# Will this change to a Trainium2 kernel pass its check?

The kernel runs 3 model parts in a row (bitnet, griffin, tinyllama) on the 8 cores of one Trainium2 chip. It is written with Tile and Bass and kept as a source tree under src/, which a build step joins into one file. The check builds it, runs it in the instruction-level simulator with the race detector on, and compares the outputs with a reference. The source before the change passes.

## The change

~~~diff
--- a/src/common/stream.py
+++ b/src/common/stream.py
@@ -18,8 +18,8 @@
         self.gate = Line(f.tc, "gate")
         self.turn = 0
         self.fine = False
-    def issue(self, s, loads, after=None, engine=None, share=WIDE):
-        engine = engine or self.f.nc.sync
+    def issue(self, s, loads, after=None, engine=None, share=WIDE, depth=None):
+        engine, flying = engine or self.f.nc.sync, []
         if after and loads:
             engine.wait_ge(after[0].sem, after[1])
         for tensor, parts in loads:
@@ -28,7 +28,10 @@
             if line.at:
                 engine.wait_ge(line.sem, line.at)
             for out, src in (piece for part in parts for piece in self.pieces(*part, share)):
-                line.up(engine.dma_start(out=out, in_=src), 16)
+                if depth and len(flying) == depth:
+                    earlier, count = flying.pop(0)
+                    engine.wait_ge(earlier.sem, count)
+                flying.append((line, line.up(engine.dma_start(out=out, in_=src), 16)))
             s.finish(line, line.at, tensor)
     def pieces(self, out, src, share):
         if not self.fine or len(out.shape) != 3 or out.shape[0] < 64:
@@ -38,10 +41,10 @@
         cuts = max(1, row // share) if count == rows else 1
         spans, width = [slice(rows * k // count, rows * (k + 1) // count) for k in range(count)], out.shape[2] // cuts
         return [(out[:, span, width * c : width * (c + 1)], src[:, span, width * c : width * (c + 1)]) for span in spans for c in range(cuts)]
-    def load(self, name, loads, engine=None, behind=(), share=WIDE):
+    def load(self, name, loads, engine=None, behind=(), share=WIDE, depth=None):
         with section(self.f, name) as s:
             if behind:
                 sp = self.f.nc.sync
                 s.finish(self.gate, self.gate.up(sp.keepalive_nop([sp.lower_ap(t[:]) for t in behind])), *behind)
-            self.issue(s, loads, engine=engine, share=share)
+            self.issue(s, loads, engine=engine, share=share, depth=depth)
 
--- a/src/griffin/gate_up.py
+++ b/src/griffin/gate_up.py
@@ -11,19 +11,19 @@
         for h in (0, 1):
             for j in (0, 1):
                 bank_of(f, g, w, h, j, 0)
-            normed = norm(f, g, s, h)
-            s.finish(f.pe, f.pe.at, (g.zG0, g.zG1)[h][0])
+            s.finish(f.pe, f.pe.up(bank_of(f, g, w, 1, 0, 1)) if h else f.pe.at + 1, (g.zG0, g.zG1)[h][0])
+        ready = f.pe.at
+        normed = [norm(f, g, s, h) for h in (1, 0)][-1]
         load(f, CURVES)
         f.nc.vector.wait_ge(f.act.sem, normed)
         for h, j in ((1, 0), (1, 1), (0, 0)):
-            finish(f, g, w, s, h, j)
+            finish(f, g, w, s, h, j, ready if (h, j) == (1, 0) else f.pe.up(bank_of(f, g, w, h, j, 1)))
         s.finish(f.pe, f.pe.at, f.banks[BANKS[0][1]])
 def last(f, g, w):
     with section(f, "griffin_gate_last") as s:
-        finish(f, g, w, s, 0, 1)
+        finish(f, g, w, s, 0, 1, f.pe.up(bank_of(f, g, w, 0, 1, 1)))
         load(f, LOGS)
-def finish(f, g, w, s, h, j):
-    ready = f.pe.up(bank_of(f, g, w, h, j, 1))
+def finish(f, g, w, s, h, j, ready):
     leave(f, g, s, h, j, ready)
     s.finish(f.pe, ready, (g.zG0, g.zG1)[h][1], w.wmg0, w.wmu0, w.wmg1, w.wmu1)
 def bank_of(f, g, w, h, j, far):
--- a/src/schedule.py
+++ b/src/schedule.py
@@ -82,7 +82,7 @@
         down.parts(f, b, w)
         shares(wire, (b.sum0, down.sources(b, 0)), (b.sum1, down.sources(b, 1)))
         late = griffin_loads.gate_r(f, gw) + griffin_loads.gate_i(f, gw) + griffin_loads.out(f, gw) + griffin_hidden[2:]
-        f.stream.load("griffin_weights", late + griffin_loads.down(f, gw), behind=[b.sum1], share=THIN)
+        f.stream.load("griffin_weights", late + griffin_loads.down(f, gw), behind=[b.sum1], share=HALF, depth=3)
         down.sums(f, b, g)
         halves(wire, (g.xG0, g.xG1), (g.z0, g.z1), "s0 h0 s1 s2 h1", squares=(g.statsx, g.row))
     down.keep_rest(f, b)
@@ -118,7 +118,7 @@
         griffin_mix_out.squares(f, g, 1)
         halves(wire, (g.zG0, g.zG1), (g.zz0, g.zz1), "s0 h0 s1 s2 h1", squares=(g.statsz, g.row))
     keys, values = tiny_loads.past(f, e)
-    f.stream.load("behind_z1", [keys] + tiny_loads.queries(f, tw), behind=g.zG0)
+    f.stream.load("keys_queries", [keys] + tiny_loads.queries(f, tw), share=HALF, depth=3)
     warm.wait(f, "z1", 2)
     back, rows = f.place("bitnet_back", hand_back.PLAN), hand_back.landing(f)
     own, last = f.place("griffin_back", griffin_back.PLAN), griffin_back.landing(f)
~~~

## Review

The diff adds a depth argument to Stream.issue and Stream.load, reorders bank_of in griffin/gate_up.py and drops behind=g.zG0 from a load in schedule.py. Starting from the first hunk: which lines and semaphores do the loads of src/common/stream.py take?

~~~text
$ cat -n src/common/stream.py | sed -n '1,50p'
1	from concourse import bass
2	from src.common.lines import Line, section
3	RING = 8
4	WIDE = 16384
5	HALF = 8192
6	THIN = 4096
7	def near_far(f, t, src, view, cols=slice(None), out=slice(None)):
8	    half, parts = src.shape[0] // 2, []
9	    for other in (False, True):
10	        rows = src[bass.ds(f.ids.die(f.nc.sync, other) * half, half), cols]
11	        n = t.shape[1] // 2
12	        parts.append((t[:, n * other : n * (other + 1), out], view(rows)))
13	    return (t, parts)
14	class Stream:
15	    def __init__(self, f):
16	        self.f = f
17	        self.ring = [Line(f.tc, f"load{i}") for i in range(RING)]
18	        self.gate = Line(f.tc, "gate")
19	        self.turn = 0
20	        self.fine = False
21	    def issue(self, s, loads, after=None, engine=None, share=WIDE):
22	        engine = engine or self.f.nc.sync
23	        if after and loads:
24	            engine.wait_ge(after[0].sem, after[1])
25	        for tensor, parts in loads:
26	            line = self.ring[self.turn % RING]
27	            self.turn += 1
28	            if line.at:
29	                engine.wait_ge(line.sem, line.at)
30	            for out, src in (piece for part in parts for piece in self.pieces(*part, share)):
31	                line.up(engine.dma_start(out=out, in_=src), 16)
32	            s.finish(line, line.at, tensor)
33	    def pieces(self, out, src, share):
34	        if not self.fine or len(out.shape) != 3 or out.shape[0] < 64:
35	            return [(out, src)]
36	        rows, row = out.shape[1], out.shape[0] // 16 * out.shape[2] * 2
37	        count = min(rows, max(1, round(rows * row / share)))
38	        cuts = max(1, row // share) if count == rows else 1
39	        spans, width = [slice(rows * k // count, rows * (k + 1) // count) for k in range(count)], out.shape[2] // cuts
40	        return [(out[:, span, width * c : width * (c + 1)], src[:, span, width * c : width * (c + 1)]) for span in spans for c in range(cuts)]
41	    def load(self, name, loads, engine=None, behind=(), share=WIDE):
42	        with section(self.f, name) as s:
43	            if behind:
44	                sp = self.f.nc.sync
45	                s.finish(self.gate, self.gate.up(sp.keepalive_nop([sp.lower_ap(t[:]) for t in behind])), *behind)
46	            self.issue(s, loads, engine=engine, share=share)
~~~

The lines show a ring of 8 Lines, one per tensor (lines 26-31): every piece of a tensor raises the same semaphore by 16, and the old waits at line 29 ask for the full count of the earlier tensor. From the import at line 2: what does Line.up return?

~~~text
$ cat -n src/common/lines.py | sed -n '1,60p'
1	from contextlib import contextmanager
2	class Line:
3	    def __init__(self, tc, name):
4	        self.sem, self.at = tc.alloc_semaphore(name), 0
5	    def up(self, inst, by=1):
6	        inst.then_inc(self.sem, by)
7	        self.at += by
8	        return self.at
9	class Section:
10	    def __init__(self):
11	        self.done = {}
12	    def finish(self, line, value, *tensors):
13	        self.done.setdefault((line.sem, value), []).extend(t[:] for t in tensors)
14	@contextmanager
15	def section(f, name):
16	    lines = f.engines + f.stream.ring + [f.stream.gate]
17	    for line in lines:
18	        line.at = 0
19	    s = Section()
20	    with f.tc.tile_critical(name=name, done=s.done):
21	        yield s
22	        for line in lines:
23	            if line.at:
24	                s.done.setdefault((line.sem, line.at), [])
~~~

Line.up returns the running total (lines 5-8), so for any piece but the last of its tensor the new wait asks for a partial total on a semaphore that later pieces of the same tensor also raise; section() restarts the totals at lines 16-18. Hazards named: that partial wait, SP blocking, the dropped behind=g.zG0, and the reordered PE banks. From wait_ge in the diff: where do lib/ files say how a wait between increments in flight is judged?

~~~text
$ grep -rnE '(?i)semaphore.{0,20}race|race.{0,40}sem|ambiguous|sem.{0,60}race' lib/concourse
(library or docs, not printed)
~~~

From the schedule.py hunks: what stands around the two loads that now pass depth=3?

~~~text
$ cat -n src/schedule.py | sed -n '60,139p'
60	        f.stream.load("bitnet_gate", hidden, share=HALF)
61	        f.stream.load("bitnet_lower", lower, share=THIN)
62	        spare = (f.consts.zero[:16, :8], m.spare)
63	        wire.hops([Piece((m.kvG, m.kvG), m.kv[:], place=lambda t, r, far: t[:], senders=SOURCES, spare=spare, local=True)], [(1, 0)])
64	        attend.step(f, m, w)
65	        wire.hops(heads[:1], [(1, 0), (2, 0)])
66	        attend.last_two(f, m)
67	        wire.hops(heads[1:], [(1, 0), (1, 1), (2, 0), (2, 1)])
68	        f.ids.read(f.nc.tensor)
69	        mix_out.early(f, m, w, 0)
70	        lift.turn_own(f, m)
71	        vectors.turn(f, False)
72	        prepare.taps(f, g)
73	        warm.wait(f, "mix1", 3)
74	        mix_out.early(f, m, w, 1)
75	        warm.wait(f, "mix2", 2)
76	        mix_out.last(f, m, b, w)
77	        exchange(wire, (b.zG0, b.zG1, b.zG2), (b.z0, b.z1, b.z2), squares=(b.stats, b.row))
78	    f.stream.load("behind_z", griffin_loads.branches(f, gw) + griffin_hidden[:2], behind=b.zG2[:1])
79	    warm.wait(f, "z", 8)
80	    with gather(f, spreads=[g.xG0, g.xG1, (g.statsx, g.statsx)], shares=[b.sum0, b.sum1], hops=2) as wire:
81	        gate_up.run(f, b, w)
82	        down.parts(f, b, w)
83	        shares(wire, (b.sum0, down.sources(b, 0)), (b.sum1, down.sources(b, 1)))
84	        late = griffin_loads.gate_r(f, gw) + griffin_loads.gate_i(f, gw) + griffin_loads.out(f, gw) + griffin_hidden[2:]
85	        f.stream.load("griffin_weights", late + griffin_loads.down(f, gw), behind=[b.sum1], share=THIN)
86	        down.sums(f, b, g)
87	        halves(wire, (g.xG0, g.xG1), (g.z0, g.z1), "s0 h0 s1 s2 h1", squares=(g.statsx, g.row))
88	    down.keep_rest(f, b)
89	    prepare.run(f, g)
90	def shared_head(m):
91	    half = lambda x, r: x[..., TOKENS_HALF * (r % 2) : TOKENS_HALF * (r % 2 + 1)]
92	    return Piece(m.mixG2, m.mix2[:], place=lambda t, r, far: half(t[:, r % 4 // 2], r), part=half)
93	def exchange(wire, landings, sources, squares, small=False, **more):
94	    pieces = [Piece(landing, source[:], small=small) for landing, source in zip(landings, sources)]
95	    order = [(1, i) for i in range(len(pieces) + 1)] + [(2, i) for i in range(len(pieces)) if not small]
96	    wire.hops(pieces + [row(*squares)], order, **more)
97	def halves(wire, landings, sources, order, squares=None):
98	    pieces = [Piece(landing, source[:]) for landing, source in zip(landings, sources)] + ([row(*squares)] if squares else [])
99	    wire.hops(pieces, [("sh".index(step[0]) + 1, int(step[1])) for step in order.split()])
100	def shares(wire, *sums):
101	    order = [(die, i) for i in range(len(sums)) for die in (0, 1)]
102	    wire.hops([Share(*one) for one in sums], order)
103	def griffin(f, b, bw, g, w, e, t, tw):
104	    with gather(f, spreads=[g.uG0, g.uG1]) as wire:
105	        branches.run(f, g, w)
106	        halves(wire, (g.uG0, g.uG1), (g.u0, g.u1), "s0 h0 s1 h1")
107	        warm.wait(f, "u", 3, bank=2)
108	    with gather(f, spreads=[g.mG0, g.mG1, g.zG0, g.zG1, (g.statsz, g.statsz)], hops=2) as wire:
109	        gates.run(f, g, w)
110	        halves(wire, (g.mG0, g.mG1), (g.m0, g.m1), "s0 h0 s1 h1")
111	        f.ids.read(f.nc.scalar)
112	        down.rest_parts(f, b, bw, range(4), (5, 6, 1, 2))
113	        griffin_mix_out.run(f, g, w, b.y, 0)
114	        down.rest_parts(f, b, bw, range(4, 7), (7, 4, 5))
115	        griffin_mix_out.squares(f, g, 0)
116	        griffin_mix_out.run(f, g, w, b.y, 1)
117	        down.rest_parts(f, b, bw, range(7, 8), (6,))
118	        griffin_mix_out.squares(f, g, 1)
119	        halves(wire, (g.zG0, g.zG1), (g.zz0, g.zz1), "s0 h0 s1 s2 h1", squares=(g.statsz, g.row))
120	    keys, values = tiny_loads.past(f, e)
121	    f.stream.load("behind_z1", [keys] + tiny_loads.queries(f, tw), behind=g.zG0)
122	    warm.wait(f, "z1", 2)
123	    back, rows = f.place("bitnet_back", hand_back.PLAN), hand_back.landing(f)
124	    own, last = f.place("griffin_back", griffin_back.PLAN), griffin_back.landing(f)
125	    with gather(f, spreads=[t.xG, (e.stats, e.stats)], shares=[g.sum1, g.sum0, b.sum2], home=[rows[:], last[128:, :]], hops=5) as wire:
126	        shares(wire, (b.sum2, down.sources(b, 2)))
127	        griffin_gate_up.run(f, g, w)
128	        griffin_down.parts(f, g, w, 1)
129	        shares(wire, (g.sum1, griffin_down.sources(g, 1)))
130	        f.stream.load("behind_sum1", tiny_loads.keys_values(f, tw) + [values], behind=[g.sum1], share=HALF)
131	        griffin_gate_up.last(f, g, w)
132	        tiny_prepare.rotation(f, t)
133	        griffin_down.parts(f, g, w, 0)
134	        shares(wire, (g.sum0, griffin_down.sources(g, 0)))
135	        down.rest_sums(f, b)
136	        griffin_down.second(f, g, e)
137	        exchange(wire, (t.xG,), (e.z,), squares=(e.stats, e.row), small=True, settle=True)
138	        hand_back.turn(f, b, back)
139	        griffin_back.turn(f, g, own, 1)
~~~

The schedule shows both depth=3 loads (85, 121) but not where fine is set. The lib/ search pointed to lib/concourse/bass_interp.py:2868, which names a race-detector replay, and gave no rule for partial waits. From pieces() line 34: where in src/ are fine, griffin_weights and the stream's loads set?

~~~text
$ grep -rnE '\.fine\b|stream\.(load|issue)|def (gate_r|gate_i|out|down|past|queries|keys_values|branches)\b|depth' src
src/griffin/loads.py:6:def branches(f, w):
src/griffin/loads.py:9:def gate_r(f, w):
src/griffin/loads.py:11:def gate_i(f, w):
src/griffin/loads.py:13:def out(f, w):
src/griffin/loads.py:18:def down(f, w):
src/schedule.py:42:    f.stream.load("bitnet_tokens", bitnet_loads.tokens(f, m), engine=f.nc.scalar)
src/schedule.py:43:    f.stream.load("bitnet_first", [vectors.first_load(f)])
src/schedule.py:46:    f.stream.load("bitnet_tables", bitnet_loads.tables(f, m), engine=f.nc.scalar)
src/schedule.py:52:    f.stream.load("bitnet_heads", bitnet_loads.heads(f, w))
src/schedule.py:55:    f.stream.fine = True
src/schedule.py:60:        f.stream.load("bitnet_gate", hidden, share=HALF)
src/schedule.py:61:        f.stream.load("bitnet_lower", lower, share=THIN)
src/schedule.py:78:    f.stream.load("behind_z", griffin_loads.branches(f, gw) + griffin_hidden[:2], behind=b.zG2[:1])
src/schedule.py:85:        f.stream.load("griffin_weights", late + griffin_loads.down(f, gw), behind=[b.sum1], share=THIN)
src/schedule.py:121:    f.stream.load("behind_z1", [keys] + tiny_loads.queries(f, tw), behind=g.zG0)
src/schedule.py:130:        f.stream.load("behind_sum1", tiny_loads.keys_values(f, tw) + [values], behind=[g.sum1], share=HALF)
src/schedule.py:148:    f.stream.load("behind_x3", tiny_loads.out(f, w), behind=t.xG)
src/common/stream.py:20:        self.fine = False
src/common/stream.py:34:        if not self.fine or len(out.shape) != 3 or out.shape[0] < 64:
src/tinyllama/loads.py:3:def past(f, t):
src/tinyllama/loads.py:5:def keys_values(f, w):
src/tinyllama/loads.py:10:def queries(f, w):
src/tinyllama/loads.py:18:def out(f, w):
src/bitnet/attend.py:23:def keys_values(m, head):
src/bitnet/attend.py:83:        f.stream.issue(s, rides, share=HALF)
~~~

From the new engine.wait_ge(earlier.sem, count) in the diff: where do the pages say what a wait below the total of several DMAs in flight proves or how it is reported?

~~~text
$ grep -rnE '(?i)semaphore.*(dma|race|increment)|dma.*semaphore|16 (queues|engines|incr)' docs
(library or docs, not printed)
~~~

fine becomes True at src/schedule.py:55, before both depth=3 loads, so pieces() may split there. The docs search pointed to docs/trainium-docs/engines/05-dma-engines.md:131-156, on ring order and on how the SDMA engines post increments separately. From line 31 of stream.py, which raises by 16: is a partial count proof that the first piece has landed?

~~~text
$ cat -n docs/trainium-docs/engines/05-dma-engines.md | sed -n '129,170p'
(library or docs, not printed)
~~~

The grep located functions of src/griffin/loads.py at lines 6-18, four of which the lines src/schedule.py:84-85 call, but it showed no shapes. From that call: how many parts does each tensor of griffin_weights have?

~~~text
$ cat -n src/griffin/loads.py | sed -n '1,30p'
1	from src.common.stream import near_far
2	def piece(f, t, name, j, count):
3	    return near_far(f, t, f.ins[name], lambda rows: rows.rearrange("(r j p) c -> j p r c", j=count, p=128)[j])
4	def pieces(f, tensors, name):
5	    return [piece(f, t, name, j, len(tensors)) for j, t in enumerate(tensors)]
6	def branches(f, w):
7	    u, y = pieces(f, (w.wu0, w.wu1), "griffin_w_u"), pieces(f, (w.wy0, w.wy1), "griffin_w_y")
8	    return [u[0], y[0], u[1], y[1]]
9	def gate_r(f, w):
10	    return pieces(f, (w.wr0, w.wr1), "griffin_w_r")
11	def gate_i(f, w):
12	    return pieces(f, (w.wi0, w.wi1), "griffin_w_i")
13	def out(f, w):
14	    return pieces(f, (w.wo0, w.wo1), "griffin_w_o")
15	def hidden(f, w):
16	    g, u = pieces(f, (w.wmg0, w.wmg1), "griffin_w_mgate"), pieces(f, (w.wmu0, w.wmu1), "griffin_w_mup")
17	    return [g[0], u[0], g[1], u[1]]
18	def down(f, w):
19	    src, cut = f.ins["griffin_w_mdown"], lambda x: x.rearrange("p (a c) -> p a c", c=512)
20	    return [(t, [(cut(t[:, :]), cut(src[128 * k : 128 * (k + 1), :]))]) for k, t in enumerate((w.wmd0, w.wmd1, w.wmd2, w.wmd3))]
~~~

The docs lines 147-152 say that two DMAs in flight on one semaphore can together fill an intermediate count, so a partial total proves nothing of the first piece. near_far (stream.py:7-13) gives two parts per tensor, and griffin/loads.py:3 uses it. From those tile names and tiny_loads: what shapes and places have the tensors of both depth=3 loads?

~~~text
$ grep -rnE '\bwr0|\bwi0|\bwmg0|\bwmd0|zG0|\bkeys\b|wq[0-9]*\b|griffin_w_r\b' src
src/griffin/gates.py:15:                opened = f.pe.up(feed(f, r, (w.wr0, w.wr1), landing, far, first=not far, last=bool(far)))
src/griffin/gates.py:16:                fed = f.pe.up(feed(f, i, (w.wi0, w.wi1), landing, far, first=not far, last=bool(far)))
src/griffin/gates.py:19:        s.finish(f.pe, fed, w.wr0, w.wi0, w.wr1, w.wi1)
src/griffin/down.py:13:    hids, weights = ((g.hid00, g.hid01), (g.hid10, g.hid11))[h], (w.wmd0, w.wmd1, w.wmd2, w.wmd3)
src/griffin/loads.py:10:    return pieces(f, (w.wr0, w.wr1), "griffin_w_r")
src/griffin/loads.py:12:    return pieces(f, (w.wi0, w.wi1), "griffin_w_i")
src/griffin/loads.py:16:    g, u = pieces(f, (w.wmg0, w.wmg1), "griffin_w_mgate"), pieces(f, (w.wmu0, w.wmu1), "griffin_w_mup")
src/griffin/loads.py:20:    return [(t, [(cut(t[:, :]), cut(src[128 * k : 128 * (k + 1), :]))]) for k, t in enumerate((w.wmd0, w.wmd1, w.wmd2, w.wmd3))]
src/griffin/gate_up.py:15:            s.finish(f.pe, f.pe.at, (g.zG0, g.zG1)[h][0])
src/griffin/gate_up.py:28:    s.finish(f.pe, ready, (g.zG0, g.zG1)[h][1], w.wmg0, w.wmu0, w.wmg1, w.wmu1)
src/griffin/gate_up.py:31:    for i, weights in enumerate(((w.wmg0, w.wmg1), (w.wmu0, w.wmu1))):
src/griffin/gate_up.py:33:        inst = feed(f, outputs, weights, (g.zG0, g.zG1)[h], far, first=not far, last=bool(far))
src/schedule.py:57:    with gather(f, spreads=[m.mixG0, m.mixG1, m.mixG2, b.zG0, b.zG1, b.zG2, (b.stats, b.stats)], hops=4, spares=[m.spare[:]], local=[m.kvG]) as wire:
src/schedule.py:77:        exchange(wire, (b.zG0, b.zG1, b.zG2), (b.z0, b.z1, b.z2), squares=(b.stats, b.row))
src/schedule.py:108:    with gather(f, spreads=[g.mG0, g.mG1, g.zG0, g.zG1, (g.statsz, g.statsz)], hops=2) as wire:
src/schedule.py:119:        halves(wire, (g.zG0, g.zG1), (g.zz0, g.zz1), "s0 h0 s1 s2 h1", squares=(g.statsz, g.row))
src/schedule.py:120:    keys, values = tiny_loads.past(f, e)
src/schedule.py:121:    f.stream.load("behind_z1", [keys] + tiny_loads.queries(f, tw), behind=g.zG0)
src/tinyllama/plan.py:37:    "wq0": ("last", 0, [128, 8, 512]),
src/tinyllama/plan.py:38:    "wq1": ("last", 8192, [128, 8, 512]),
src/tinyllama/loads.py:12:    for other, t in enumerate((w.wq0, w.wq1)):
src/tinyllama/attend.py:31:                keys = t.k2[:] if slot is None else t.kT[:, 2 * g + a, slot]
src/tinyllama/attend.py:32:                nc.tensor.matmul(out[32 * q : 32 * q + 32], lhsT=t.q[:, g, 32 * a : 32 * a + 32], rhs=keys, start=a == 0, stop=a == 1 and slot is not None)
src/tinyllama/attend.py:41:            out, keys = (first, second)[j // 3][:, j % 3, :], 128 if j < 5 else OWN
src/tinyllama/attend.py:42:            inst = nc.tensor.transpose(out[:keys, at : at + rows], p[:rows, 128 * j : 128 * j + keys], eye[:rows, :rows])
src/tinyllama/qkv.py:10:    outputs += [(f.banks[0][:, TOKENS * j : TOKENS * (j + 1)], (w.wq0, w.wq1), j) for j in range(4)]
src/tinyllama/qkv.py:19:        s.finish(f.pe, f.pe.at, w.wq0, w.wq1, w.wkv, *t.xG, t.stats, c.ones32)
src/bitnet/plan.py:47:    **landing("zG0", "stem", 0, [128, 4, 320]),
src/bitnet/plan.py:72:    WEIGHTS[f"wq{_i}"] = ("front", 10240 + 5120 * _i, [128, 10, 256])
src/bitnet/loads.py:29:    for i, t in enumerate((w.wq0, w.wq1)):
src/bitnet/attend.py:16:    bank, wq = f.banks[4 + head % 2], (w.wq0, w.wq1) if head < 2 else (w.wqs,)
src/bitnet/attend.py:18:        lhsT = wq[k // 10][:, k % 10, 128 * head : 128 * (head + 1)] if head < 2 else w.wqs[:, k, :]
src/bitnet/attend.py:21:    s.finish(f.pe, n, *wq, m.hT, bank)
src/bitnet/attend.py:28:        keys = t0 + n
src/bitnet/attend.py:29:        nc.tensor.matmul(out, lhsT=q[:, t0 : t0 + n], rhs=features(kv)[:, :keys], start=True, stop=False)
src/bitnet/attend.py:30:        inst = nc.tensor.matmul(out[:, t0:keys], lhsT=f.consts.ident[:n, :n], rhs=f.consts.causal[:n, :n], start=False, stop=True)
src/bitnet/gate_up.py:11:    t, z = (((w.wg0, w.wu0), b.zG0), ((w.wg1, w.wu1), b.zG1), ((w.wg2, w.wu2), b.zG2))[piece]
src/bitnet/gate_up.py:34:        s.finish(f.pe, ready, w.wg0, w.wu0, w.wg1, w.wu1, w.wg2, w.wu2, *b.zG0, *b.zG1, *b.zG2)
~~~

The docs lines settle the hardware meaning but not what the check reports. The first lib/ search pointed to lib/concourse/bass_interp.py:2868, on the race-detector replay before the semaphore increment. From there: where does the simulator judge a wait whose value lies below what DMAs in flight may add?

~~~text
$ grep -rnE '(?i)(in.flight|unordered|concurrent|ambigu|different).{0,80}(increment|semaphore)|SemaphoreRace|sem(aphore)?_race|race_detector' lib/concourse
(library or docs, not printed)
~~~

Plan lines 37-38 of src/tinyllama/plan.py give wq0 and wq1 the shape [128, 8, 512], and lib/concourse/race_detector.pyi:42 names a SemaphoreRace kind; both greps left open how queries() cuts wq0. From src/tinyllama/loads.py:10-12: is each wq tile one part or several?

~~~text
$ cat -n src/tinyllama/loads.py | sed -n '1,24p'
1	from concourse import bass
2	from src.common.stream import near_far
3	def past(f, t):
4	    return [(x, [(x[:], f.ins[f"tinyllama_{n}_past"][:, 0].rearrange("b (p j) e -> p b (j e)", j=5))]) for n, x in (("k", t.k), ("v", t.runs))]
5	def keys_values(f, w):
6	    parts = []
7	    for i, name in enumerate(("tinyllama_w_k", "tinyllama_w_v")):
8	        parts += near_far(f, w.wkv, f.ins[name], chunks, out=slice(64 * i, 64 * i + 64))[1]
9	    return [(w.wkv, parts)]
10	def queries(f, w):
11	    src, loads = f.ins["tinyllama_w_q"], []
12	    for other, t in enumerate((w.wq0, w.wq1)):
13	        rows = src[bass.ds(f.ids.die(f.nc.sync, bool(other)) * 1024, 1024), :]
14	        loads.append((t, [(t[:], chunks(rows))]))
15	    return loads
16	def chunks(rows):
17	    return rows.rearrange("(k p) c -> p k c", p=128)
18	def out(f, w):
19	    return [near_far(f, w.wo, f.ins["tinyllama_w_o"], chunks)]
~~~

The same grep showed src/griffin/gate_up.py finishing halves of zG0 and zG1 at lines 15 and 28, while the placement of those tiles stays unread. From the gate_up hunk: does the new order of bank_of and norm leave every count reachable and every bank apart?

~~~text
$ cat -n src/griffin/gate_up.py | sed -n '1,65p'
1	from concourse import mybir
2	from src.common.lines import section
3	from src.common.norm import inverse_root, spread
4	from src.common.tables import CURVES, LOGS, load
5	from src.griffin.config import WIDTH
6	from src.griffin.feed import feed, pair, side_by_side, twice
7	ACT, OP = mybir.ActivationFunctionType, mybir.AluOpType
8	BANKS, NORM = ((4, 5), (6, 7)), (0, 3)
9	def run(f, g, w):
10	    with section(f, "griffin_gate") as s:
11	        for h in (0, 1):
12	            for j in (0, 1):
13	                bank_of(f, g, w, h, j, 0)
14	            normed = norm(f, g, s, h)
15	            s.finish(f.pe, f.pe.at, (g.zG0, g.zG1)[h][0])
16	        load(f, CURVES)
17	        f.nc.vector.wait_ge(f.act.sem, normed)
18	        for h, j in ((1, 0), (1, 1), (0, 0)):
19	            finish(f, g, w, s, h, j)
20	        s.finish(f.pe, f.pe.at, f.banks[BANKS[0][1]])
21	def last(f, g, w):
22	    with section(f, "griffin_gate_last") as s:
23	        finish(f, g, w, s, 0, 1)
24	        load(f, LOGS)
25	def finish(f, g, w, s, h, j):
26	    ready = f.pe.up(bank_of(f, g, w, h, j, 1))
27	    leave(f, g, s, h, j, ready)
28	    s.finish(f.pe, ready, (g.zG0, g.zG1)[h][1], w.wmg0, w.wmu0, w.wmg1, w.wmu1)
29	def bank_of(f, g, w, h, j, far):
30	    bank = f.banks[BANKS[h][j]]
31	    for i, weights in enumerate(((w.wmg0, w.wmg1), (w.wmu0, w.wmu1))):
32	        outputs = [(bank[:, 256 * i + 128 * k : 256 * i + 128 * (k + 1)], 2 * j + k, i == k == 0) for k in (0, 1)]
33	        inst = feed(f, outputs, weights, (g.zG0, g.zG1)[h], far, first=not far, last=bool(far))
34	    return inst
35	def norm(f, g, s, h):
36	    bank, rbc = f.banks[NORM[h]], (g.rbc0, g.rbc1)[h]
37	    summed = spread(f, bank[:, :128], g.statsz, 128 * h)
38	    f.nc.scalar.wait_ge(f.pe.sem, summed)
39	    normed = inverse_root(f, rbc[:], bank[:, :128], WIDTH)
40	    s.finish(f.pe, summed, g.statsz, f.consts.ones32)
41	    s.finish(f.act, normed, bank, f.consts.eps)
42	    return normed
43	def leave(f, g, s, h, j, ready):
44	    nc, bank, rbc = f.nc, f.banks[BANKS[h][j]], (g.rbc0, g.rbc1)[h]
45	    t, gel, v = ((g.t0, g.gel0, g.v0), (g.t1, g.gel1, g.v1))[j]
46	    out = ((g.hid00, g.hid01), (g.hid10, g.hid11))[h][j]
47	    nc.vector.wait_ge(f.pe.sem, ready)
48	    at = f.dve.up(nc.vector.tensor_tensor(out=t[:], in0=pair(bank), in1=twice(rbc), op=OP.mult))
49	    nc.scalar.wait_ge(f.dve.sem, at)
50	    n = f.act.up(nc.scalar.activation(out=gel[:], in_=t[:], func=ACT.Gelu_apprx_tanh))
51	    at = f.dve.up(nc.vector.tensor_tensor(out=v[:], in0=pair(bank, 256), in1=twice(rbc), op=OP.mult))
52	    nc.vector.wait_ge(f.dve.sem, at)
53	    nc.vector.wait_ge(f.act.sem, n)
54	    at = f.dve.up(nc.vector.tensor_tensor(out=out[:], in0=gel[:], in1=v[:], op=OP.mult))
55	    s.finish(f.act, n, t)
56	    s.finish(f.dve, at, out, t, gel, v, rbc, bank)
~~~

src/tinyllama/loads.py:12-14 shows wq0 and wq1 as one part each; feed() and the tile placements stay unread. Does the check report the partial wait on the ring semaphore that stream.py would now set?

## Verdict

1. The change paces DMA issue: with depth=3, SP waits for the running total of a piece three back. Before, the ring wait asked for everything issued so far in the section on that Line (stream.py:28-29), with nothing later in flight on it.
2. All pieces of a tensor raise one semaphore by 16 (stream.py:30-31, lines.py:5-8). fine is True from schedule.py:55. For wq0, [128, 8, 512] (tinyllama/plan.py:37) in one part (tinyllama/loads.py:14), row is 128 // 16 * 512 * 2 = 8192, and share HALF = 8192 gives 8 pieces (stream.py:36-38).
3. Before piece 4, SP waits for 16 while pieces 1, 2 and 3 may all be in flight on that semaphore. Each DMA posts its increments engine by engine, so pieces 2 and 3 can help to reach 16 (05-dma-engines.md:147-152). Different increments can meet the wait. This weighs most and should fire; griffin_weights likely has the same fault earlier.
4. SP blocking: each new wait names DMAs already issued, so it closes no cycle by itself.
5. PE counts: ready is 1, raised by bank_of(1, 0, 1), and the zG0 value of at + 1 is the same 1. Norm totals follow in program order (gate_up.py:35-42). The far banks stay those of gate_up.py:8. feed() is unread, so this is weighed as open, likely harmless.
6. Dropping behind=g.zG0 leaves placement order to Tile; who shares memory with wq0 and the keys was not read, so it stays open.

Forecast: semaphore race.

## The check

~~~text
tile_stack_bitnet_griffin_tinyllama.py: 45 modules, 1918 lines
E   concourse.bass_interp.WorkerRaceCondition: Worker process crashed during simulation: 1 (exit code 1), 2 (exit code 1), 3 (exit code 1), 4 (exit code 1)
E   Worker 1 raised bass_rust.SemaphoreRace: SP (I-38768) waits for semaphore $105 load0 >= 256, which can be met by SP (I-9724) (incremented it to 256) and also by SP (I-9726) (incremented it to 288): on hardware the wait may pass after either.
E   (The other workers' errors are in this exception's `raised`, and on stderr.)
1 failed
~~~

## Finding the cause

The check ends in a SemaphoreRace: SP waits for load0 >= 256 while increments to 256 and to 288 can both meet it, which fits a partial total of one ring Line. A cure likely spreads pieces over several Lines. From s.finish in stream.py: where does lib/concourse/tile.py describe done=, for a tensor under several semaphores?

~~~text
$ grep -rnE '\bdone\b' lib/concourse/tile.py
(library or docs, not printed)
~~~

The message shows load0 already at 288, and fewer Lines would carry more increments each. From then_inc in lines.py: what upper limit do the libraries put on a semaphore value?

~~~text
$ grep -rnE '(?i)(max.{0,12}sem(aphore)?_?.{0,8}val|sem.{0,20}(overflow|65535|32767|0x7fff|exceeds))' lib/concourse
(nothing)
~~~

The changed schedule also drops behind=g.zG0, which put a nop of SP on g.zG0 ahead of these loads (stream.py:43-45). From that hunk: where are the plans for the last, keys and griffin landing tiles placed?

~~~text
$ grep -rnE 'f\.place\(|\.place\b|"zG[01]"|"wr0"|"wmd|"w[rio]|"wm|"last"' src
src/griffin/plan.py:10:    "statsz": ("last", 16384, [8, 256], F32),
src/griffin/plan.py:11:    "row": ("last", 18432, [1, 256], F32),
src/griffin/plan.py:15:        f"m{_h}": ("work", 512 * _h, [128, 2, 128]),
src/griffin/plan.py:16:        f"zz{_h}": ("work", 1024 + 512 * _h, [128, 2, 128]),
src/griffin/plan.py:17:        f"sq{_h}": ("work", 3840 + 512 * _h, [128, 2, 128]),
src/griffin/plan.py:18:        f"z{_h}": ("work", 4864 + 512 * _h, [128, 2, 128]),
src/griffin/plan.py:19:        f"yy{_h}": ("work", 4864 + 512 * _h, [128, 2, 128]),
src/griffin/plan.py:20:        f"rbc{_h}": ("work", 5888 + 512 * _h, [128, 128], F32),
src/griffin/plan.py:24:        f"x1{_h}": ("work", 11840 + 1024 * _h, [128, 2, 128], F32),
src/griffin/plan.py:29:        f"feed{_h}": ("wide", 16384 + 1024 * _h, [128, 2, 128], F32),
src/griffin/plan.py:30:        f"trail{_h}": ("wide", 18432 + 1024 * _h, [128, 2, 128], F32),
src/griffin/plan.py:33:        **landing(f"mG{_h}", "wide", 4096 * _h, [128, 4, 2, 128]),
src/griffin/plan.py:36:    PLAN[f"sum{_h}"] = ("wide", 4096 * _h, [128, 8, 256])
src/griffin/plan.py:42:        PLAN[f"hid{_h}{_j}"] = ("work", (3072, 0, 2048, 2560)[2 * _h + _j], [128, 2, 128])
src/griffin/plan.py:44:    "wu": ("last", 0, 2, 256),
src/griffin/plan.py:45:    "wy": ("last", 8192, 2, 256),
src/griffin/plan.py:46:    "wr": ("stem", 19968, 2, 256),
src/griffin/plan.py:47:    "wi": ("stem", 0, 2, 256),
src/griffin/plan.py:48:    "wo": ("stem", 8192, 2, 256),
src/griffin/plan.py:49:    "wmg": ("front", 0, 2, 512),
src/griffin/plan.py:50:    "wmu": ("front", 16384, 2, 512),
src/griffin/plan.py:54:    WEIGHTS[f"wmd{_k}"] = ("side", 4096 * _k, [128, 2048])
src/griffin/hand_back.py:3:PLAN = {"own0": ("work", 6912, [128, 256]), "own1": ("work", 7424, [128, 256])}
src/schedule.py:32:    m, b, w = f.place("front", FRONT), f.place("back", BACK), f.place("bitnet_w", WEIGHTS)
src/schedule.py:33:    g, gw = f.place("griffin", GRIFFIN), f.place("griffin_w", GRIFFIN_WEIGHTS)
src/schedule.py:34:    e, t, tw = f.place("early", EARLY), f.place("late", LATE), f.place("tinyllama_w", TINYLLAMA_WEIGHTS)
src/schedule.py:35:    f.vectors = f.place("vector", vectors.PLAN)
src/schedule.py:123:    back, rows = f.place("bitnet_back", hand_back.PLAN), hand_back.landing(f)
src/schedule.py:124:    own, last = f.place("griffin_back", griffin_back.PLAN), griffin_back.landing(f)
src/schedule.py:141:        home += [(lambda r: griffin_back.place(last, 1, r), own.own1[:])]
src/schedule.py:158:        wire.hops((), (), home=[(lambda r: griffin_back.place(last, 0, r), own.own0[:])], filled=[last[:128, :]])
src/common/arena.py:8:    "work": 14336,
src/common/arena.py:9:    "wide": 21120,
src/common/arena.py:14:    "last": 21184,
src/common/arena.py:36:        return Places({name: self.place(f"{prefix}_{name}", *row) for name, row in table.items()})
src/common/consts.py:18:    c = f.consts = f.place("const", PLAN)
src/common/exchange.py:72:        (self.near, self.far), self.source, self.place, self.part = landing, source, place, part
src/common/exchange.py:78:        return self.place(self.far if far else self.near, r, far) if r in self.senders else self.spare[1][:, r]
src/tinyllama/plan.py:4:    "row": ("last", 19648, [1, 48], F32),
src/tinyllama/plan.py:7:    "sq": ("last", 19456, [128, 2, 48]),
(74 lines in all)
~~~

The grep in lib/concourse/tile.py gave nothing on done= of tile_critical, and the limit search in lib/ printed nothing; the plan lines put wu at last 0 and wy at last 8192, where wq0 and wq1 also lie. From section() in lines.py: where do the pages define done= and several conditions on one tensor?

~~~text
$ grep -rnE 'done=|tile_critical' docs/trainium-docs/programming-models/02-tile.md
(library or docs, not printed)
~~~

From the SemaphoreRace text: what does check.log add on the instructions of SP, I-38768, I-9724 and I-9726?

~~~text
$ grep -rnE 'SemaphoreRace|load[0-7]|I-38768|stream.py|schedule.py' check.log
29:bass_rust.SemaphoreRace: SP (I-38768) waits for semaphore $105 load0 >= 256, which can be met by SP (I-9724) (incremented it to 256) and also by SP (I-9726) (incremented it to 288): on hardware the wait may pass after either.
43:bass_rust.SemaphoreRace: SP (I-38768) waits for semaphore $105 load0 >= 256, which can be met by SP (I-9724) (incremented it to 256) and also by SP (I-9726) (incremented it to 288): on hardware the wait may pass after either.
57:bass_rust.SemaphoreRace: SP (I-38768) waits for semaphore $105 load0 >= 256, which can be met by SP (I-9724) (incremented it to 256) and also by SP (I-9726) (incremented it to 288): on hardware the wait may pass after either.
71:bass_rust.SemaphoreRace: SP (I-38768) waits for semaphore $105 load0 >= 256, which can be met by SP (I-9724) (incremented it to 256) and also by SP (I-9726) (incremented it to 288): on hardware the wait may pass after either.
86:E   Worker 1 raised bass_rust.SemaphoreRace: SP (I-38768) waits for semaphore $105 load0 >= 256, which can be met by SP (I-9724) (incremented it to 256) and also by SP (I-9726) (incremented it to 288): on hardware the wait may pass after either.
~~~

The plan listing gave rows of src/griffin/plan.py without the helper that expands wr and wmg. From its lines 44-54: what shapes do those tiles get?

~~~text
$ cat -n src/griffin/plan.py | sed -n '40,60p'
40	        PLAN[f"{_n}{_h}"] = ("tail", 15360 + 1024 * (3 * _h + _i), [128, 2, 128], F32)
41	    for _j in (0, 1):
42	        PLAN[f"hid{_h}{_j}"] = ("work", (3072, 0, 2048, 2560)[2 * _h + _j], [128, 2, 128])
43	WEIGHTS = {
44	    "wu": ("last", 0, 2, 256),
45	    "wy": ("last", 8192, 2, 256),
46	    "wr": ("stem", 19968, 2, 256),
47	    "wi": ("stem", 0, 2, 256),
48	    "wo": ("stem", 8192, 2, 256),
49	    "wmg": ("front", 0, 2, 512),
50	    "wmu": ("front", 16384, 2, 512),
51	}
52	WEIGHTS = {f"{n}{j}": (zone, at + 16 * cols * j, [128, 8, cols]) for n, (zone, at, count, cols) in WEIGHTS.items() for j in range(count)}
53	for _k in range(4):
54	    WEIGHTS[f"wmd{_k}"] = ("side", 4096 * _k, [128, 2048])
~~~

docs/trainium-docs/programming-models/02-tile.md:147 says that a tile under several keys counts as finished once all are reached, and that values restart at a section's entry; the plan makes wr tiles [128, 8, 256]. From section() at lines.py:16-24: what must hold for two sections in turn that use one semaphore?

~~~text
$ cat -n docs/trainium-docs/programming-models/02-tile.md | sed -n '134,170p'
(library or docs, not printed)
~~~

For a semaphore listed under done=, 02-tile.md:157 has Tile hold a section's increments back until the section before it has reached its count; line 147 lets sections share a semaphore and allows one tile under several keys. That leaves the partial total within one section as the fault. Does rotating pieces over depth Lines, each awaited whole before reuse, remove it while at most depth pieces stay in flight?

The message names an SP wait for load0 >= 256 that the increments to 256 and to 288 can both meet. In Stream.issue each tensor has one Line, and each of its pieces raises that semaphore by 16 (src/common/stream.py, lines.py:5-8). With depth=3 the added engine.wait_ge(earlier.sem, count) waits for the total of one piece while later pieces of the same tensor, on the same semaphore, are in flight. The engines of a DMA post their increments separately, so later pieces can fill the count before the earlier piece has landed. Before the change the ring wait asked for everything issued so far in the section on that Line (line 29 of the source before the change). The added wait on a partial total, with the pieces in flight on one Line, set it off.

~~~diff
--- a/src/common/stream.py
+++ b/src/common/stream.py
@@ -19,20 +19,27 @@
         self.turn = 0
         self.fine = False
     def issue(self, s, loads, after=None, engine=None, share=WIDE, depth=None):
-        engine, flying = engine or self.f.nc.sync, []
+        engine, sent = engine or self.f.nc.sync, 0
+        lanes = [self.ring[(self.turn + k) % RING] for k in range(depth or 0)]
+        self.turn += len(lanes)
         if after and loads:
             engine.wait_ge(after[0].sem, after[1])
         for tensor, parts in loads:
-            line = self.ring[self.turn % RING]
-            self.turn += 1
-            if line.at:
-                engine.wait_ge(line.sem, line.at)
+            used = {}
+            if not depth:
+                line = self.ring[self.turn % RING]
+                self.turn += 1
+                if line.at:
+                    engine.wait_ge(line.sem, line.at)
             for out, src in (piece for part in parts for piece in self.pieces(*part, share)):
-                if depth and len(flying) == depth:
-                    earlier, count = flying.pop(0)
-                    engine.wait_ge(earlier.sem, count)
-                flying.append((line, line.up(engine.dma_start(out=out, in_=src), 16)))
-            s.finish(line, line.at, tensor)
+                if depth:
+                    line = lanes[sent % depth]
+                    sent += 1
+                    if line.at:
+                        engine.wait_ge(line.sem, line.at)
+                used[line] = line.up(engine.dma_start(out=out, in_=src), 16)
+            for line, at in used.items():
+                s.finish(line, at, tensor)
     def pieces(self, out, src, share):
         if not self.fine or len(out.shape) != 3 or out.shape[0] < 64:
             return [(out, src)]
~~~

The SemaphoreRace on load0 should go away, since each Line carries at most one unfinished piece whenever SP waits on it, and each tensor is finished at the last total of every Line it used. The check likely passes; the unread feed() and the new PE order are the remaining risk.

~~~text
tile_stack_bitnet_griffin_tinyllama.py: 45 modules, 1925 lines
Relative error of output 0 in the simulator: 6.164e-03
Relative error of output 1 in the simulator: 7.808e-03
Relative error of output 2 in the simulator: 7.855e-03
1 passed
~~~

The fix was run again with one part left out at a time (lines of the changed kernel):
- src/common/stream.py:22: needed; without it: E   NameError: name 'lanes' is not defined
- src/common/stream.py:26: needed; without it: E   NameError: name 'used' is not defined
- src/common/stream.py:31: needed; without it: E   NameError: name 'flying' is not defined

## Why

With depth=3, Stream.issue in src/common/stream.py made SP wait for the running total of an earlier piece, while every piece of a tensor raised the same ring semaphore by 16. Later pieces of that tensor could already be issued, so their increments could help to meet the count. The run ended in a SemaphoreRace: SP's wait for load0 >= 256 could be met by the increment to 256 and by the one to 288. The message names no tile. The patch changed Stream.issue alone, to rotate the pieces over three Lines, and the check passed.

In these runs, the waits in Stream.issue on a ring Line held where they asked for everything issued on it so far in the section, and failed where they could ask for less.

Read before the verdict: src/common/stream.py:1-50, src/common/lines.py:1-60, src/schedule.py:60-139, docs/trainium-docs/engines/05-dma-engines.md:129-170, src/griffin/loads.py:1-30, src/tinyllama/loads.py:1-24, src/griffin/gate_up.py:1-65.
